# Will this change to a Trainium2 kernel pass its check?

The kernel runs 3 model parts in a row (gptneo, yuan, nllbd) on the 8 cores of one Trainium2 chip. It is written with Tile and Bass and kept as a source tree under src/, which a build step joins into one file. The check builds it, runs it in the instruction-level simulator with the race detector on, and compares the outputs with a reference. The source before the change passes.

## The change

~~~diff
--- a/src/schedule.py
+++ b/src/schedule.py
@@ -61,7 +61,7 @@
     env.warm.spin(50)
     small = yuan("small")
     own, gath = own_gath = neo_hand.settle(env, neo, got, second, parts)
-    cached.turn(11)
+    cached.turn(10)
     rstd = yuan_project.scale(env, gath, small)
     raw_qk = yuan_project.queries_keys(env, gath, qkv)
     held = rope.tiles(yuan)
~~~

## Review

The change lowers one argument in the file that holds cached.turn(11), to cached.turn(10). Where is the method turn defined, and where else in src/ is it or cached used?

~~~text
$ grep -rnE 'turn\(|cached' src
src/gptneo/norm.py:16:def turn(env, place, table, xn):
src/nllbd/memory.py:4:def turn(env, place, tiles, i, memT):
src/nllbd/attend.py:5:def turn(env, place, name, in_, bias, bank, engine):
src/nllbd/hidden.py:4:def turn(env, place, held, bias):
src/schedule.py:49:    first.turn(halves=False)
src/schedule.py:50:    hT = neo_norm.turn(env, neo, first, xn)
src/schedule.py:53:    cached = keys.Keys(env, yuan)
src/schedule.py:56:    second.turn()
src/schedule.py:64:    cached.turn(11)
src/schedule.py:69:    cached.begin(2)
src/schedule.py:71:    cached.keep()
src/schedule.py:74:    by_head = cached.by_head
src/schedule.py:77:        cached.turn()
src/schedule.py:91:    spread, pz = soft.turn(env, copies), yuan("pz")
src/schedule.py:123:    qT = attend.turn(env, nllbd, "qT_a", held[:, 0, :], bias[:, 0:1], 5, "dve")
src/schedule.py:124:    kT = attend.turn(env, nllbd, "kT_a", held[:, 1, :], bias[:, 1:2], 6, "act")
src/schedule.py:133:        memory.turn(env, nllbd, tiles, i, memT)
src/schedule.py:145:    qT = attend.turn(env, nllbd, "qT_c", held[:, 0, :], bias[:, 0:1], 4, "dve")
src/schedule.py:166:    hidT = hidden.turn(env, nllbd, held, bias)
src/common/vectors.py:24:    def turn(self, halves=True):
src/yuan/soft.py:29:def turn(env, copies):
src/yuan/keys.py:43:    def turn(self, n=1):
~~~

The grep showed cached is keys.Keys, built at line 53 of src/schedule.py, and turn(self, n=1) is at line 43 of src/yuan/keys.py. What does Keys.turn do with n, and which tiles and banks does it touch?

~~~text
$ cat -n src/yuan/keys.py | sed -n '1,80p'
1	from src.common import evac
2	from src.common.kinds import BF16, P
3	from src.common.section import Ring
4	from src.yuan.config import HEADS, KEY_PIECES, PAST, POSITIONS, STAGES
5	from src.yuan.weights import load_keys
6	HALF = POSITIONS // 2
7	SETS = 3
8	class Keys:
9	    def __init__(self, env, place, ahead=STAGES):
10	        self.env, self.place = env, place
11	        self.stages = [load_keys(env, place, g) for g in range(ahead)]
12	        self.by_head, self.begun, self.open = [], 0, []
13	        self.turning = Ring(env, "turn", ("first", "second"), SETS)
14	        self.keeping = Ring(env, "keep", ("dve", "act"), SETS)
15	    def begin(self, n=1):
16	        env = self.env
17	        for _ in range(min(n, KEY_PIECES - self.begun)):
18	            g = self.begun
19	            self.begun += 1
20	            stage = self.stages[g]
21	            if g % (KEY_PIECES // HEADS) == 0:
22	                self.by_head.append(self.place(f"keys{len(self.by_head)}"))
23	            banks = [env.arena.bank(f"yuan_turn{g}_{i}", 4 + g % 2 * 2 + i, [P, HALF, P], BF16) for i in range(2)]
24	            guard, sems = self.turning.section({("first", 1): [banks[0]], ("second", 1): [banks[1], stage, env.consts.eye]})
25	            with guard:
26	                for i, role in enumerate(("first", "second")):
27	                    for k in range(HALF):
28	                        last = env.nc.tensor.transpose(banks[i][:, k, :], stage[:, i * HALF + k, :], env.consts.eye[:])
29	                    last.then_inc(sems[role], 1)
30	            self.open.append((g, banks, self.by_head[-1]))
31	            if len(self.stages) < KEY_PIECES:
32	                self.stages.append(load_keys(env, self.place, len(self.stages)))
33	    def keep(self):
34	        nc = self.env.nc
35	        for g, banks, keys in self.open:
36	            guard, sems = self.keeping.section({("dve", 1): [banks[0], keys], ("act", 1): [banks[1], keys]})
37	            with guard:
38	                for i, engine in enumerate(("dve", "act")):
39	                    first = g * POSITIONS % PAST + i * HALF
40	                    copied = evac.copy(nc, engine, keys[:, :, first : first + HALF], banks[i][:].rearrange("p s b -> p b s"))
41	                    copied.then_inc(sems[engine], 1)
42	        self.open = []
43	    def turn(self, n=1):
44	        for _ in range(min(n, KEY_PIECES - self.begun)):
45	            self.begin()
46	            self.keep()
~~~

The earlier grep listed the uses of cached at lines 53, 64, 69, 71, 74 and 77 of src/schedule.py. In which order do they stand among the other steps, and how often does the loop around line 77 run?

~~~text
$ cat -n src/schedule.py | sed -n '1,80p'
1	from src.common.arena import Arena, Placer
2	from src.common.consts import Consts
3	from src.common.env import Env
4	from src.common.exchange import Exchange
5	from src.common.kinds import ENGINE, P
6	from src.common.order import wait_for
7	from src.common.stream import Stream
8	from src.common.vectors import Table
9	from src.common.warm import Warm
10	from src.gptneo import down as neo_down
11	from src.gptneo import hand as neo_hand
12	from src.gptneo import norm as neo_norm
13	from src.gptneo import up as neo_up
14	from src.gptneo import weights as neo_weights
15	from src.gptneo.plan import PLAN as NEO
16	from src.nllbd import attend, center, hand, hidden, memory, project, weights
17	from src.nllbd.config import BIASES, COLUMNS, SB
18	from src.nllbd.plan import PLAN as NLLBD
19	from src.yuan import hand as yuan_hand
20	from src.yuan import keys, rope, scores, soft, values
21	from src.yuan import project as yuan_project
22	from src.yuan import weights as yuan_weights
23	from src.yuan.config import OCTS, PIECES
24	from src.yuan.plan import PLAN as YUAN
25	ALL = {ENGINE.SP, ENGINE.PE, ENGINE.Activation, ENGINE.DVE, ENGINE.Pool}
26	def run(tc, ins, outs):
27	    with tc.sbuf_pool(name="arena", bufs=1) as sbuf, tc.psum_pool(name="banks", bufs=1) as psum:
28	        env = Env(tc, ins, outs, Arena(sbuf, psum))
29	        env.stream, env.exchange = Stream(env), Exchange(env)
30	        with tc.manual_schedule(engines=ALL):
31	            layers(env)
32	def layers(env):
33	    nc = env.nc
34	    neo, yuan, nllbd = (Placer(env.arena, name, plan) for name, plan in (("neo", NEO), ("yuan", YUAN), ("nllbd", NLLBD)))
35	    x = neo("x")
36	    env.stream.load(x, (x[:], env.ins["gptneo_x"][:, :]))
37	    first, second = Table(env, "first", 0, 5), Table(env, "second", 1024, 5)
38	    first.add("gptneo_g_m", "gptneo_b_m", "gptneo_b_up")
39	    second.add("gptneo_b_down", "yuan_g_a", "yuan_cos", "yuan_sin")
40	    for block in COLUMNS:
41	        second.add(f"nllbd_g_{block}", f"nllbd_b_{block}", *(f"nllbd_{b}" for b in BIASES[block]))
42	    second.add("nllbd_b_ck", "nllbd_b_cv", "nllbd_b_o", "nllbd_b_co", "nllbd_b_down")
43	    first.load()
44	    ups, downs = neo_weights.load_up(env, neo), neo_weights.load_down(env, neo, second.as_load())
45	    qkv = yuan_weights.load_qkv(env, yuan)
46	    env.consts, env.warm = Consts(env), Warm(env)
47	    pid = nc.gpsimd.partition_id()
48	    xn = neo_norm.scales(env, neo, x)
49	    first.turn(halves=False)
50	    hT = neo_norm.turn(env, neo, first, xn)
51	    env.consts.later(env)
52	    hidT = neo_up.run(env, neo, first, hT, ups)
53	    cached = keys.Keys(env, yuan)
54	    part = neo_down.run(env, neo, hidT, downs)
55	    got = neo_hand.scatter(env, neo, part)
56	    second.turn()
57	    parts = neo_hand.own_parts(env, neo, x, second, pid)
58	    trig = rope.angles(env, yuan, second)
59	    output_bias = weights.residual_biases(env, nllbd, second)
60	    yuan_project.fold_gain(env, second, qkv, 0, 16)
61	    env.warm.spin(50)
62	    small = yuan("small")
63	    own, gath = own_gath = neo_hand.settle(env, neo, got, second, parts)
64	    cached.turn(11)
65	    rstd = yuan_project.scale(env, gath, small)
66	    raw_qk = yuan_project.queries_keys(env, gath, qkv)
67	    held = rope.tiles(yuan)
68	    q = rope.rotate(env, held, raw_qk, rstd, trig, 0)
69	    cached.begin(2)
70	    qT = rope.turn_queries(env, yuan, q)
71	    cached.keep()
72	    k = rope.rotate(env, held, raw_qk, rstd, trig, 1)
73	    raw, kept, p, copies = scores.banks(env), yuan("scores"), yuan("p"), yuan("copies")
74	    by_head = cached.by_head
75	    for i in range(4):
76	        scores.head(env, raw, by_head[0], qT, 0, i * P // 4, (i + 1) * P // 4)
77	        cached.turn()
78	    wo = yuan_weights.load_out(env, yuan)
79	    vals = [yuan_weights.load_values(env, yuan, g) for g in range(PIECES)]
80	    tiles = {}
~~~

Keys.begin transposes piece g into banks 4 to 7 by parity and issues later loads; schedule.py runs turn(11), begin(2), keep, then four single turns between scores.head. What are KEY_PIECES, STAGES, HEADS and PAST?

~~~text
$ cat -n src/yuan/config.py | sed -n '1,60p'
1	from src.common.kinds import CORES, P
2	D = 2048
3	KD = D // P
4	HEADS = 16 // CORES
5	E = 128
6	HE = HEADS * E
7	PAST = 128
8	EPS = 1e-6
9	SCALE = 0.088388348
10	C8 = ("core_a", "core_b", "hbm")
11	SHARDS = {
12	    "yuan_w_q": (None, C8),
13	    "yuan_w_k": (None, C8),
14	    "yuan_w_v": (None, C8),
15	    "yuan_k_past": (None, C8, None, None),
16	    "yuan_v_past": (None, C8, None, None),
17	    "yuan_w_o": (C8, None),
18	}
19	POSITIONS = 16
20	KEY_PIECES = HEADS * PAST // POSITIONS
21	STAGES = 8
22	PASSING, SHORT = 7, 1024
23	RUN = 8
24	SEQUENCES = 4
25	BLOCKS = SEQUENCES * HEADS
26	ROWS = P // BLOCKS
27	OCTS = P // SEQUENCES
28	PIECE = 2
29	PIECES = OCTS // PIECE
30	QKV_PIECE = 4
~~~

KEY_PIECES is 2 * 128 / 16 = 16, so both versions begin all 16 pieces: before 11 + 2 + 3, after 10 + 2 + 4; all loads are issued by piece 7. src/schedule.py lines 75 to 77 interleave scores.head with cached.turn. What follows line 80 that reads by_head or uses PSUM banks next?

~~~text
$ cat -n src/schedule.py | sed -n '78,130p'
78	    wo = yuan_weights.load_out(env, yuan)
79	    vals = [yuan_weights.load_values(env, yuan, g) for g in range(PIECES)]
80	    tiles = {}
81	    weights.load(env, nllbd, tiles, "w_a", "wo")
82	    own_scores = soft.own_scores(env, yuan, q, k, small)
83	    scores.keep(env, kept, raw, 0)
84	    scores.head(env, raw, by_head[1], qT, 1, 0, P // 4)
85	    soft.head(env, p, copies, scores.by_sequence(env, kept, 0), own_scores, small, 0)
86	    scores.head(env, raw, by_head[1], qT, 1, P // 4, P)
87	    scores.keep(env, kept, raw, 1)
88	    soft.head(env, p, copies, scores.by_sequence(env, kept, 1), own_scores, small, 1)
89	    raw_v = yuan_project.values_bank(env)
90	    yuan_project.values(env, raw_v, gath, qkv, 0, 10)
91	    spread, pz = soft.turn(env, copies), yuan("pz")
92	    yuan_project.values(env, raw_v, gath, qkv, 10, 16)
93	    v_new = yuan_project.new_values(env, yuan, raw_v, rstd)
94	    soft.spread(env, pz, spread, 0, OCTS // 4)
95	    diag = soft.diagonal(env, yuan, small)
96	    soft.spread(env, pz, spread, OCTS // 4, OCTS)
97	    mix = values.bank(env)
98	    for g in range(PIECES):
99	        values.piece(env, mix, vals[g], pz, g)
100	        if g == 0:
101	            values.new_position(env, mix, v_new, diag)
102	    mixT = values.finish(env, yuan, mix)
103	    part = yuan_hand.project(env, yuan, mixT, wo, 0)
104	    got = yuan_hand.scatter(env, yuan, part, 0)
105	    mid = center.gains(env, nllbd, second, tiles, "a")
106	    part = yuan_hand.project(env, yuan, mixT, wo, 1)
107	    fold = lambda block, mid: (center.means(env, nllbd, mid, block), center.biases(env, nllbd, second, tiles, block))
108	    mean, bias = fold("a", mid)
109	    mine = yuan("own")
110	    yuan_hand.settle(env, got, own, mine, 0)
111	    gath = yuan_gath = yuan_hand.announce(env, yuan, got, own, mine)
112	    center.subtract(env, mid, mean)
113	    whole = neo_hand.output(env, neo, own_gath[1])
114	    raw = attend.banks(env, "a", P)
115	    attend.masks(env, raw, env.consts.mask[:])
116	    out = project.product(env, gath, mid, "a", (0, 1, 4))
117	    small, arrived = project.scale(env, nllbd, gath, "a")
118	    rest = part
119	    base = hand.base(env, nllbd, mine[:, 0, :], output_bias["a"], "a")
120	    env.stream.hold(arrived)
121	    weights.load(env, nllbd, tiles, "mem", "wck", "wcv", "w_c")
122	    held = project.scaled(env, nllbd, out, small, "a")
123	    qT = attend.turn(env, nllbd, "qT_a", held[:, 0, :], bias[:, 0:1], 5, "dve")
124	    kT = attend.turn(env, nllbd, "kT_a", held[:, 1, :], bias[:, 1:2], 6, "act")
125	    attend.scores(env, raw, qT, kT, masked=True)
126	    p = attend.soft(env, nllbd, raw, small, "a")
127	    env.warm.spin(8)
128	    mixT = attend.mixed(env, nllbd, p, [held[:, 2, :]], bias[:, 2:3], "a")
129	    part = hand.project(env, nllbd, "a", lambda n: [(mixT[:], tiles["wo"][:, n * 512 : (n + 1) * 512])])
130	    got = hand.scatter(env, nllbd, part, "a")
~~~

The stages and keys tiles are placed through the YUAN plan. At which offsets do they lie, and which other tiles share those bytes?

~~~text
$ cat -n src/yuan/plan.py | sed -n '1,80p'
1	from src.common.arena import KB
2	from src.common.kinds import BF16, CORES, FP32, P
3	from src.yuan.config import BLOCKS, E, HE, HEADS, KD, KEY_PIECES, PAST, PIECE, PIECES, POSITIONS, QKV_PIECE, OCTS, ROWS, RUN, SEQUENCES, STAGES
4	PLAN = {
5	    "cos": ([P, 64], FP32, "const", 2368),
6	    "sin": ([P, 64], FP32, "const", 2624),
7	    "nsin": ([P, 64], FP32, "const", 2880),
8	    "wo": ([P, HEADS, 2048], BF16, "wo", 0),
9	    "rot_a": ([P, 4, E], FP32, "act", 0),
10	    "rot_b": ([P, 4, E], FP32, "act", 2 * KB),
11	    "qk": ([P, 4, E], BF16, "act", 4 * KB),
12	    "v_new": ([P, HEADS, E], BF16, "act", 5 * KB),
13	    "qT": ([P, P, HEADS], BF16, "act", 5 * KB + 512),
14	    "scores": ([P, HEADS, P], FP32, "act", 6 * KB),
15	    "p": ([P, HEADS, PAST], BF16, "act", 7 * KB),
16	    "copies": ([P, RUN, SEQUENCES, HEADS, ROWS], BF16, "act", 8 * KB + 512),
17	    "pz": ([P, OCTS, RUN, BLOCKS], BF16, "act", 20 * KB),
18	    "diag": ([P, HEADS, P], BF16, "act", 10 * KB + 512),
19	    "mixT": ([P, HEADS, P], BF16, "act", 11 * KB),
20	    "small": ([P, 32], FP32, "act", 11 * KB + 512),
21	    "scratch": ([P, E], FP32, "act", 2 * KB),
22	    "part0": ([P, CORES, P], BF16, "act", 12 * KB),
23	    "part1": ([P, CORES, P], BF16, "act", 14 * KB),
24	    "got0": ([P, CORES, P], BF16, "act", 16 * KB),
25	    "got1": ([P, CORES, P], BF16, "act", 18 * KB),
26	    "first": ([P, CORES, P], BF16, "act", 20 * KB),
27	    "rest": ([P, CORES, P], BF16, "act", 22 * KB),
28	    "own": ([P, 2, P], BF16, "act", 35 * KB + 512),
29	    "msg": ([P, 70], FP32, "act", 36 * KB),
30	    "gath": ([P, CORES, 70], FP32, "act", 36 * KB + 320),
31	}
32	for i in range(KD // QKV_PIECE):
33	    PLAN[f"qkv{i}"] = ([P, QKV_PIECE, 3, HE], BF16, "qkv", i * QKV_PIECE * 3 * HE * 2)
34	for h in range(HEADS):
35	    PLAN[f"keys{h}"] = ([P, P, PAST], BF16, "keys", h * 32 * KB)
36	for g in range(KEY_PIECES):
37	    PLAN[f"stage{g}"] = ([P, POSITIONS, E], BF16, "big", 32 * KB + g % STAGES * 4 * KB)
38	for g in range(PIECES):
39	    PLAN[f"vals{g}"] = ([P, PIECE, RUN, E], BF16, "big", g * 4 * KB)
~~~

The section ring orders the transposes and copies. How does Ring.section take waits and semaphores, and does it depend on how many sections were opened?

~~~text
$ cat -n src/common/section.py | sed -n '1,80p'
1	class Ring:
2	    def __init__(self, env, name, roles, count):
3	        self.env, self.name, self.used = env, name, 0
4	        self.sets = [{role: env.tc.alloc_semaphore(f"{name}_{role}{i}") for role in roles} for i in range(count)]
5	    def section(self, finished):
6	        sems = self.sets[self.used % len(self.sets)]
7	        self.used += 1
8	        done = {(sems[role], n): list(tiles) for (role, n), tiles in finished.items()}
9	        return self.env.tc.tile_critical(name=f"{self.name}{self.used}", done=done), sems
~~~

Piece banks are 4 + g % 2 * 2 + i. Which other places in src/ take a PSUM bank that these could overlap?

~~~text
$ grep -rnE '\.bank\(' src
src/gptneo/down.py:8:    banks = [env.arena.bank(f"neo_y{n}", 2 + n, [P, 4, P]) for n in range(BANKS)]
src/gptneo/norm.py:20:        turned = env.arena.bank(f"neo_turned{i}", 6 + i, [P, 8, P], BF16)
src/gptneo/hand.py:24:    total = env.arena.bank("neo_total", 0, [P, HALVES, P])
src/gptneo/hand.py:25:    turned = [env.arena.bank(f"neo_own_turned{h}", 1 + h, [P, P]) for h in range(HALVES)]
src/gptneo/hand.py:43:        turned = env.arena.bank(f"neo_out{h}", 6 + h, [P, CORES, P], BF16)
src/gptneo/up.py:8:    banks = [env.arena.bank(f"neo_pre{i}", i, [P, PER_BANK, P], FP32) for i in range(KU // PER_BANK)]
src/nllbd/hand.py:14:        y = env.arena.bank(f"nllbd_y_{block}{n}", n, [P, 4, P])
src/nllbd/hand.py:27:    total = env.arena.bank(f"nllbd_total_{block}", 2, [P, P])
src/nllbd/hand.py:31:    turned = env.arena.bank(f"nllbd_own_{block}", 3, [P, P])
src/nllbd/hand.py:38:    total = env.arena.bank("nllbd_total_m", 2, [P, P])
src/nllbd/project.py:11:    outs = [env.arena.bank(f"nllbd_proj_{block}{i}", bank, [P, n]) for i, bank in enumerate(banks)]
src/nllbd/memory.py:5:    turned = env.arena.bank(f"nllbd_mem{i}", 6 + i % 2, [P, KD, P], BF16)
src/nllbd/memory.py:11:    raw = env.arena.bank("nllbd_kc", 6, [HE, SOURCE])
src/nllbd/memory.py:18:    raw = env.arena.bank("nllbd_vc", 7, [P, SB, HE])
src/nllbd/weights.py:9:    raw = env.arena.bank("nllbd_res", 5, [P, 3, P])
src/nllbd/prepare.py:14:    banks = [env.arena.bank(f"nllbd_lift_{block}{i}", 6 + i, [P, n]) for i in range(2)]
src/nllbd/attend.py:6:    turned = env.arena.bank(f"nllbd_{name}_turned", bank, [P, P], BF16)
src/nllbd/attend.py:12:    return [env.arena.bank(f"nllbd_scores_{block}{h}", 2 + h, [P, n]) for h in range(HEADS)]
src/nllbd/attend.py:37:    mix = env.arena.bank(f"nllbd_mix_{block}", 5, [HE, P])
src/nllbd/attend.py:39:        turned = env.arena.bank(f"nllbd_pT_{block}{h}", 4 - 4 * h, [P, blocks, P], BF16)
src/nllbd/hidden.py:8:        turned = env.arena.bank(f"nllbd_hid{i}", 2 + i, [P, KU // 2, P], BF16)
src/nllbd/center.py:12:    raw = env.arena.bank(f"nllbd_mean_{block}", 6, [P, n])
src/nllbd/center.py:21:    raw = env.arena.bank(f"nllbd_bias_{block}", 7, [P, n])
src/schedule.py:97:    mix = values.bank(env)
src/common/warm.py:11:        out = self.env.arena.bank(f"warm{self.count}", bank, [P, WIDTH])
src/common/vectors.py:26:        turned = self.env.arena.bank(f"{self.name}_turned", self.bank, [P, P], BF16)
src/yuan/soft.py:30:    turned = env.arena.bank("yuan_p_turned", 4, [P, RUN, P], BF16)
src/yuan/hand.py:10:        y = env.arena.bank(f"yuan_y{half}{n}", n, [P, 4, P])
src/yuan/hand.py:21:    total = env.arena.bank(f"yuan_total{half}", 2, [P, P])
src/yuan/hand.py:27:    turned = env.arena.bank("yuan_own_turned", 3, [P, P])
src/yuan/hand.py:38:    turned = env.arena.bank("yuan_out", 7, [P, CORES, P], BF16)
src/yuan/values.py:5:    return env.arena.bank("yuan_mix", 5, [P, P, HEADS])
src/yuan/project.py:17:    out = env.arena.bank("yuan_qk", 0, [P, 4, 2, 64])
src/yuan/project.py:23:    return env.arena.bank("yuan_v", 6, [P, HE])
src/yuan/rope.py:7:    raw = env.arena.bank("yuan_angles", 4, [P, 2, 64])
src/yuan/rope.py:29:    turned = env.arena.bank("yuan_q_turned", 1, [P, HEADS, P], BF16)
src/yuan/scores.py:5:    return [env.arena.bank(f"yuan_raw{h}", 2 + h, [P, P]) for h in range(HEADS)]
src/yuan/scores.py:12:    out = env.arena.bank(f"yuan_by_row{h}", h, [P, P])
src/yuan/keys.py:23:            banks = [env.arena.bank(f"yuan_turn{g}_{i}", 4 + g % 2 * 2 + i, [P, HALF, P], BF16) for i in range(2)]
~~~

The semaphore sets of the key rings are reused every three sections. What do the docs say on done, critical sections and semaphore reuse?

~~~text
$ grep -rnE 'critical|manual_schedule' docs
(library or docs, not printed)
~~~

The grep in docs pointed to docs/trainium-docs/programming-models/02-tile.md for critical sections. What does it say on done counts, on semaphore reset and on a section reusing a semaphore?

~~~text
$ cat -n docs/trainium-docs/programming-models/02-tile.md | sed -n '116,186p'
(library or docs, not printed)
~~~

The docs showed that done counts are per section entry and that increments of this core wait for the previous section's count. The stages lie in region big at 32 KB and above, keys in region keys. Which plans place other tiles in these two regions?

~~~text
$ grep -rnE '"(big|keys)"' src
src/gptneo/plan.py:22:    PLAN[f"up{k}"] = ([P, UP_PIECE, UNITS], BF16, "big", 32 * KB + k * UP_PIECE * UNITS * 2)
src/gptneo/plan.py:27:    PLAN[f"down{c}"] = ([P, D], BF16, "big", c * D * 2)
src/nllbd/plan.py:5:    "w_a": ([P, KD, 3 * HE], BF16, "keys", 0),
src/nllbd/plan.py:6:    "wo": ([P, D], BF16, "keys", 6 * KB),
src/nllbd/plan.py:7:    "w_c": ([P, KD, HE], BF16, "keys", 8 * KB),
src/nllbd/plan.py:8:    "wco": ([P, D], BF16, "keys", 10 * KB),
src/nllbd/plan.py:9:    "wck": ([P, KD, HE], BF16, "keys", 12 * KB),
src/nllbd/plan.py:10:    "wcv": ([P, KD, HE], BF16, "keys", 14 * KB),
src/nllbd/plan.py:11:    "w_m": ([P, KD, UNITS], BF16, "keys", 16 * KB),
src/nllbd/plan.py:12:    "down": ([P, KU, D], BF16, "keys", 24 * KB),
src/nllbd/plan.py:13:    "mem": ([P, SB, D], BF16, "keys", 32 * KB),
src/nllbd/plan.py:14:    "memT": ([P, KD, SOURCE], BF16, "keys", 38 * KB),
src/nllbd/plan.py:15:    "kcT": ([P, SOURCE], BF16, "keys", 44 * KB),
src/nllbd/plan.py:16:    "vc": ([P, SB, HE], BF16, "keys", 44 * KB + 768),
src/nllbd/plan.py:17:    "mid_a": ([P, KD, 3 * HE], BF16, "keys", 46 * KB),
src/nllbd/plan.py:18:    "mid_c": ([P, KD, HE], BF16, "keys", 52 * KB),
src/nllbd/plan.py:19:    "mid_m": ([P, KD, UNITS], BF16, "keys", 54 * KB),
src/nllbd/plan.py:48:PLAN["mean_a"] = ([P, COLUMNS["a"]], BF16, "keys", 62 * KB)
src/nllbd/plan.py:49:PLAN["mean_c"] = ([P, COLUMNS["c"]], BF16, "keys", 63 * KB + 512)
src/common/arena.py:14:        ("big", 64 * KB),
src/common/arena.py:15:        ("keys", 64 * KB),
src/yuan/plan.py:35:    PLAN[f"keys{h}"] = ([P, P, PAST], BF16, "keys", h * 32 * KB)
src/yuan/plan.py:37:    PLAN[f"stage{g}"] = ([P, POSITIONS, E], BF16, "big", 32 * KB + g % STAGES * 4 * KB)
src/yuan/plan.py:39:    PLAN[f"vals{g}"] = ([P, PIECE, RUN, E], BF16, "big", g * 4 * KB)
~~~

The region grep showed that nllbd w_a and wo overlay keys0 and vals8 to vals15 overlay the stages; schedule.py lines 78 to 81 request these loads after the loop in both versions. The remaining question for the check: does postponing one piece per step break any wait?

## Verdict

1. KEY_PIECES is 2 * 128 / 16 = 16. Before: 11 + 2 + 3 pieces, with the fourth single turn empty (keys.py line 44). Now: 10 + 2 + 4 = 16. Each piece is still copied before scores.head of head 1.
2. Availability: head 0 needs pieces 0 to 7 and turn(10) covers them. keys1 is placed at g = 8, so by_head[1] exists at line 84.
3. Banks: begin(2) opens pieces 10 and 11, in banks 4, 5 and 6, 7, which are disjoint. yuan_qk takes bank 0, q_turned bank 1, raw banks 2 and 3. Banks 4, 6 and 5 go to p_turned, yuan_v and mix after piece 15 is traced.
4. Stages: load g + 8 is issued in begin of g = 0 to 7, inside turn(10), so the loads keep their order. Tile orders vals8 to vals15 behind the stage readers through the "second" count.
5. Semaphores: section g still takes set g % 3. The Tile documentation says that counts start at section entry and that an increment waits for the previous section's count.
6. Queues: keep 15 now stands after the fourth scores.head and ahead of own_scores and scores.keep. It waits for transposes traced earlier, whose banks wait for keep 13. No cycle appears.
7. The heaviest risk is a read of keys1 before keep 15. Tile adds that wait from the done entries. Placement of w_a over keys0 stays behind the head 0 matmuls. The likely outcome is a pass.

Forecast: passes.

## The check

~~~text
tile_stack_gptneo_yuan_nllbd.py: 42 modules, 1297 lines
Relative error of output 0 in the simulator: 2.730e-03
Relative error of output 1 in the simulator: 4.072e-03
Relative error of output 2 in the simulator: 7.029e-03
1 passed
~~~

## What the pass rests on

The check passed, but it did not show why. In the changed order piece 15 is kept after the fourth scores.head of head 0, ahead of head 1. Does safety rest on the "act" entry for keys in line 36 of src/yuan/keys.py?

The done entry ("act", 1) lists keys, so Tile makes scores.head of head 1 on PE wait for the Activation copy of the second half of piece 15. In the changed order no scores.head step of head 0 stands between the transposes of piece 15 and head 1. With keys listed under "dve" alone, the matmuls wait for the DVE half only and should read bytes of keys1 that the Activation copy is still writing. The bank entries stay, so the bank reuse waits remain.

~~~diff
--- a/src/yuan/keys.py
+++ b/src/yuan/keys.py
@@ -33,7 +33,7 @@
     def keep(self):
         nc = self.env.nc
         for g, banks, keys in self.open:
-            guard, sems = self.keeping.section({("dve", 1): [banks[0], keys], ("act", 1): [banks[1], keys]})
+            guard, sems = self.keeping.section({("dve", 1): [banks[0], keys], ("act", 1): [banks[1]]})
             with guard:
                 for i, engine in enumerate(("dve", "act")):
                     first = g * POSITIONS % PAST + i * HALF
~~~

The build succeeds and the simulator likely reports a data race (RaceCondition) on yuan_keys1 between an Activation copy of src/yuan/keys.py and a PE matmul of src/yuan/scores.py.

~~~text
tile_stack_gptneo_yuan_nllbd.py: 42 modules, 1297 lines
E   concourse.bass_interp.WorkerRaceCondition: Worker process crashed during simulation: 5 (exit code 1), 8 (exit code 1)
E   Worker 5 raised bass_rust.RaceCondition: Single-core race (core 4)
E   READ(yuan_keys1_999) without proper synchronization with prior op WRITE(yuan_keys1_999) which is Activation instruction #38, but this READ is only synchronized with Activation instructions through #37.
E   Prior Instruction I-1332 : ACT TensorCopy wait:S[turn_second2]>=5 out=[dt.bfloat16@yuan_keys1_999_set+104:[[16384, 128], [128, 128], [1, 8]]] in=[dt.bfloat16@yuan_turn14_1_1308_set:[[1024, 128], [1, 128], [128, 8]]]  update:S[keep_act2]++1 layer=timed_kernel
E   Current Instruction I-3831 :  PE Ldweights wait:S[keep_dve0]>=6 in=[dt.bfloat16@yuan_keys1_999_set:[[16384, 128], [1, 128]]] tile_size=(128, 128) tile_position=(0, 0)  layer=timed_kernel
E   Prior WRITE AP: PhysicalAccessPattern(ap=[[16384, 128], [128, 128], [1, 8]], offset=104, dtype=dt.bfloat16, dynamic_ap_info=None, memref='yuan_keys1_999', memsetref='yuan_keys1_999_set', shape_register=None, bass_ap=None)
E   Current READ AP: PhysicalAccessPattern(ap=[[16384, 128], [1, 128]], offset=0, dtype=dt.bfloat16, dynamic_ap_info=None, memref='yuan_keys1_999', memsetref='yuan_keys1_999_set', shape_register=None, bass_ap=None)
E   Shadow view of prior WRITE:989
E   Shadow view of current READ:993
E   Prior Instruction Traceback:
E     File "test_sim_stack_gptneo_yuan_nllbd.py", line 1161, in test_tile_stack_gptneo_yuan_nllbd
E       _rtest()
E     File "test_sim_stack_gptneo_yuan_nllbd.py", line 867, in test_tile_stack_gptneo_yuan_nllbd
E       _ret = tile_stack_gptneo_yuan_nllbd_kernel(tc, ins, outs)
E     File "src/main.py:8, in tile_stack_gptneo_yuan_nllbd_kernel
E       schedule__run(tc, ins, outs)
E     File "src/schedule.py:31, in schedule__run
E       schedule__layers(env)
E     File "src/schedule.py:77, in schedule__layers
E       cached.turn()
E     File "src/yuan/keys.py:46, in turn
E       self.keep()
E     File "src/yuan/keys.py:40, in keep
E       copied = common_evac__copy(nc, engine, keys[:, :, first : first + yuan_keys__HALF], banks[i][:].rearrange("p s b -> p b s"))
E     File "src/common/evac.py:4, in common_evac__copy
E       return nc.scalar.copy(out=out, in_=in_)
E   Current Instruction Traceback:
E     File "test_sim_stack_gptneo_yuan_nllbd.py", line 1161, in test_tile_stack_gptneo_yuan_nllbd
E       _rtest()
E     File "test_sim_stack_gptneo_yuan_nllbd.py", line 867, in test_tile_stack_gptneo_yuan_nllbd
E       _ret = tile_stack_gptneo_yuan_nllbd_kernel(tc, ins, outs)
E     File "src/main.py:8, in tile_stack_gptneo_yuan_nllbd_kernel
E       schedule__run(tc, ins, outs)
E     File "src/schedule.py:31, in schedule__run
E       schedule__layers(env)
E     File "src/schedule.py:84, in schedule__layers
E       yuan_scores__head(env, raw, by_head[1], qT, 1, 0, common_kinds__P // 4)
E     File "src/yuan/scores.py:8, in yuan_scores__head
E       env.nc.tensor.matmul(raw[h][:, b : b + 1], lhsT=keys[:, b, :], rhs=qT[:, b, h : h + 1], start=True, stop=True, skip_group_check=True)
E   caused by RuntimeError: in instruction I-3831: OpDebugInfo(OpDebugInfoData { op_name: None, tensorizer_id: None, filename: Some("tile_stack_gptneo_yuan_nllbd.py"), lineno: Some(1012), bass_funcname: Some("yuan_scores__head"), kernel_name: Some("test_tile_stack_gptneo_yuan_nllbd:timed_kernel"), 
E   (The other workers' errors are in this exception's `raised`, and on stderr.)
1 failed
~~~

## Why

With turn(10) in src/schedule.py, Keys still begins all 16 pieces: 10 + 2 + 4, before 11 + 2 + 3 with an empty fourth single turn. Piece 15 is now kept after the last scores.head of head 0, still ahead of head 1, and src/yuan/keys.py lists keys under both "dve" and "act". This version passed. With keys removed from the "act" entry, the simulator reported a RaceCondition on yuan_keys1: the PE Ldweights of head 1 waited on keep_dve0, but not for the Activation copy of piece 14 that updates keep_act2. The runs do not isolate piece 15, bank order or stage loads, and the old order was not tried without that entry. In these runs, head 1's read of keys1 held while both copying engines' entries listed the tile, and raced when only the DVE entry did.

Read before the verdict: src/yuan/keys.py:1-80, src/schedule.py:1-80, src/yuan/config.py:1-60, src/schedule.py:78-130, src/yuan/plan.py:1-80, src/common/section.py:1-80, docs/trainium-docs/programming-models/02-tile.md:116-186.
